# Will this change to a Trainium2 kernel pass its check?

The kernel runs 3 model parts in a row (bertb, ebf, cerebras) on the 8 cores of one Trainium2 chip. It is written with Tile and Bass and kept as a source tree under src/, which a build step joins into one file. The check builds it, runs it in the instruction-level simulator with the race detector on, and compares the outputs with a reference. The source before the change passes.

## The change

~~~diff
--- a/src/cerebras/fold.py
+++ b/src/cerebras/fold.py
@@ -7,9 +7,9 @@
     b = column("cerebras_b_a")
     k.nc.vector.tensor_copy(k.t["ba2"][:], k.t["vec"][:, b : b + 12]).then_inc(k.s.dve, 1)
     return n._replace(dve=n.dve + 1)
-def keys_queries(k, n, bank):
+def keys_queries(k, n, dve, bank):
     nc, s, t = k.nc, k.s, k.t
-    nc.tensor.wait_ge(s.dve, n.dve)
+    nc.tensor.wait_ge(s.dve, dve)
     for j, name in enumerate("qk"):
         w = k.u[f"cerebras_{name}"]
         stream.arrived(nc.tensor, s, w)
--- a/src/ebf/mlp.py
+++ b/src/ebf/mlp.py
@@ -1,5 +1,5 @@
 from src.common import hidden, norm, stream, transpose
-from src.common.mm import accumulate, cols, halves, pair, warm
+from src.common.mm import accumulate, cols, halves, pair
 from src.common.types import ACT
 from src.common.vec import column
 from src.ebf.config import D, EPS, OWN
@@ -15,7 +15,6 @@
     return n._replace(dve=n.dve + 4, pool=n.pool + 2, act=n.act + 1)
 def turn(k, n, dve):
     nc, s, t = k.nc, k.s, k.t
-    warm(k, 2, 8)
     nc.tensor.wait_ge(s.dve, dve)
     transpose.to_psum(nc, s, k.arena, t["xhat2"], t["ident"], OWN, (0, 1))
     outs = [t["h2T"][:, c, :] for c in range(6)]
--- a/src/schedule.py
+++ b/src/schedule.py
@@ -108,9 +108,10 @@
     n = merge.project(k, n)
     n = merge.emit(k, n)
     n = fold.bias_column(k, n)
+    column = n.dve
     n = mlp.norm_m(k, n)
     normed = n.dve
-    n = fold.keys_queries(k, n, 3)
+    n = fold.keys_queries(k, n, column, 3)
     n = mlp.turn(k, n, normed)
     before_up = n
     mlp.up(k, n, n.dve)
~~~

## Review

The change lets keys_queries wait for a DVE count taken before mlp.norm_m, and drops warm(k, 2, 8) from mlp.turn. This look opens src/schedule.py: what stands before and after the changed lines, and which counts are passed on?

~~~text
$ cat -n src/schedule.py | sed -n '60,139p'
60	    cer_load.columns(k, pid)
61	    ebf_load.position_bias(k)
62	    n = project.frames(k, n)
63	    n = project.emit(k, n)
64	    n = project.half_of_b(k, n)
65	    n = attend_order.emit(k, n)
66	    n = ffn.pads(k, n)
67	    n = mix.send_segs(k, n)
68	    n = mix.send_rest(k, n)
69	    padded = n.pool
70	    n = ffn.zero_rows(k, n)
71	    load.late_sync(k)
72	    ebf_load.rows(k, n.pool)
73	    ffn.residual(k)
74	    n = vec.transpose(nc, s, n, k.arena, t["vec_rows"], t["ident"], t["vec"], 4)
75	    n = ffn.project(k, n, padded)
76	    stream.load(nc, s, [u for u in k.u.values() if 0 < u.after <= ebf_plan.PE_ATTEND])
77	    projected = n.pe
78	    n = norms.norm_a(k, n)
79	    exchange.grant(k, "kv_free", pe=projected)
80	    normed = n.dve
81	    n = taps.gate(k, n)
82	    n = taps.merge(k, n)
83	    before_up = n
84	    ffn.up(k, n, normed)
85	    n = ffn.down(k, before_up)
86	    n = norms.norm_m1(k, n, bertb_plan.PE_DOWN + 1)
87	    return taps.select(k, n)
88	def ebf(k, n, pid):
89	    n = norm_in.emit(k, n)
90	    n = ebf_project.keys(k, n)
91	    n = ebf_project.values(k, n)
92	    ebf_project.send(k, n)
93	    n = taps.prob_rows(k, n)
94	    n = norms.norm_m0(k, n, bertb_plan.PE_END)
95	    output.send(k, n)
96	    exchange.grant(k, "hand_free", dve=n.dve)
97	    n = gate.up(k, n)
98	    n = ebf_project.queries(k, n)
99	    queries = n
100	    n = gate.scale(k, n)
101	    ebf_attend.begin(k, queries._replace(pe=n.pe))
102	    n = gate.gains(k, n)
103	    n = taps.late_pads(k, n)
104	    n = ebf_attend.emit(k, n)
105	    n = cer_load.zero(k, n)
106	    cer_load.rows(k, n, pid)
107	    stream.load(k.nc, k.s, [u for u in k.u.values() if u.after > ebf_plan.PE_ATTEND])
108	    n = merge.project(k, n)
109	    n = merge.emit(k, n)
110	    n = fold.bias_column(k, n)
111	    n = mlp.norm_m(k, n)
112	    normed = n.dve
113	    n = fold.keys_queries(k, n, 3)
114	    n = mlp.turn(k, n, normed)
115	    before_up = n
116	    mlp.up(k, n, n.dve)
117	    n = fold.weights(k, n, "kq", ebf_plan.PE_NORM_M + 1)
118	    n = mlp.down(k, before_up._replace(dve=n.dve))
119	    n = hand.norm_rows(k, n)
120	    normed = n.dve
121	    n = fold.values(k, n, 1)
122	    n = hand.send(k, n, normed)
123	    n = fold.weights(k, n, "v", ebf_plan.PE_HAND + 1)
124	    exchange.grant(k, "cer_free", dve=n.dve)
125	    ebf_output.send(k, n)
126	    exchange.collect(k, "out0", output.SENDS, k.s.done[0], k.dram["y0"])
127	    exchange.close(k, n, k.s.done[0])
128	    return n
129	def cerebras(k, n, pid):
130	    n = cer_load.masks(k, n)
131	    cer_load.residual(k, pid)
132	    n = cer_project.emit(k, n)
133	    n = cer_attend.emit(k, n)
134	    n = cer_out.emit(k, n)
135	    n = cer_mlp.emit(k, n)
136	    exchange.collect(k, "out1", ebf_output.SENDS, k.s.done[1], k.dram["y1"])
137	    for i in range(2):
138	        n = cer_mlp.total(k, n, i)
139	        cer_output.send(k, n, i)
~~~

The change alters the wait at the head of keys_queries in src/cerebras/fold.py. This look opens that file: which tiles and banks does keys_queries read and write, and which semaphores does it wait for or raise?

~~~text
$ cat -n src/cerebras/fold.py | sed -n '1,70p'
1	from src.cerebras.plan import B_V
2	from src.common import stream
3	from src.common.mm import accumulate, cols
4	from src.common.types import ALU
5	from src.common.vec import column
6	def bias_column(k, n):
7	    b = column("cerebras_b_a")
8	    k.nc.vector.tensor_copy(k.t["ba2"][:], k.t["vec"][:, b : b + 12]).then_inc(k.s.dve, 1)
9	    return n._replace(dve=n.dve + 1)
10	def keys_queries(k, n, bank):
11	    nc, s, t = k.nc, k.s, k.t
12	    nc.tensor.wait_ge(s.dve, n.dve)
13	    for j, name in enumerate("qk"):
14	        w = k.u[f"cerebras_{name}"]
15	        stream.arrived(nc.tensor, s, w)
16	        for a in range(2):
17	            ps = k.arena.bank(bank, 128, 1, 2 * j + a)
18	            op = accumulate(nc, ps, [(w.tensor[:, c, 128 * a : 128 * a + 128], t["ba2"][:, c : c + 1]) for c in range(12)])
19	    op.then_inc(s.pe, 1)
20	    nc.vector.wait_ge(s.pe, n.pe + 1)
21	    bias = t["vec"][:, column("cerebras_b_q") : column("cerebras_b_k") + 2]
22	    nc.vector.tensor_tensor(t["bqk2"][:], k.arena.bank(bank, 128, 4), bias, ALU.add).then_inc(s.dve, 1)
23	    return n._replace(pe=n.pe + 1, dve=n.dve + 1)
24	def values(k, n, bank):
25	    nc, s, t = k.nc, k.s, k.t
26	    w = k.u["cerebras_v"]
27	    stream.arrived(nc.tensor, s, w)
28	    row = k.arena.bank(bank, 1, 256)
29	    accumulate(nc, row, [(t["ba2"][:, c : c + 1], w.tensor[:, c, :]) for c in range(12)]).then_inc(s.pe, 1)
30	    nc.vector.wait_ge(s.first["row2"], 64)
31	    nc.vector.wait_ge(s.pe, n.pe + 1)
32	    b_v = t["rows2"][0:1, B_V : B_V + 256]
33	    nc.vector.tensor_tensor(b_v, row, b_v, ALU.add).then_inc(s.dve, 1)
34	    return n._replace(pe=n.pe + 1, dve=n.dve + 1)
35	def weights(k, n, names, pe):
36	    nc, s = k.nc, k.s
37	    gain = cols(k.t["vec"], column("cerebras_g_a"), 12)
38	    nc.vector.wait_ge(s.pe, pe)
39	    for j, name in enumerate(names):
40	        w, dve = k.u[f"cerebras_{name}"].tensor, n.dve + 12 * j
41	        for c in range(6):
42	            nc.vector.tensor_scalar(w[:, c], w[:, c], gain[c], None, ALU.mult).then_inc(s.dve, 1)
43	        for c in range(6):
44	            nc.vector.wait_ge(s.dve, dve + c + 1)
45	            nc.vector.scalar_tensor_tensor(w[:, c], w[:, c + 6], gain[c + 6], w[:, c], ALU.mult, ALU.add).then_inc(s.dve, 1)
46	    return n._replace(dve=n.dve + 12 * len(names))
~~~

The change removes the warm call from turn in src/ebf/mlp.py. This look opens that file: what do norm_m and turn read, write, wait for and raise, and in which PSUM banks?

~~~text
$ cat -n src/ebf/mlp.py | sed -n '1,75p'
1	from src.common import hidden, norm, stream, transpose
2	from src.common.mm import accumulate, cols, halves, pair, warm
3	from src.common.types import ACT
4	from src.common.vec import column
5	from src.ebf.config import D, EPS, OWN
6	from src.ebf.plan import B_DOWN
7	def norm_m(k, n):
8	    nc, s, t = k.nc, k.s, k.t
9	    x = pair(k.arena, 4, OWN)
10	    nc.vector.wait_ge(s.pe, n.pe)
11	    norm.stats(nc, s, n.dve, n.pool, x, t["stat"], OWN, 0, EPS, t["par"], shift=False)
12	    norm.apply(nc, s, n.dve + 3, n.pool + 2, halves(t["xhat2"][:]), x, t["stat"], OWN, 0)
13	    nc.scalar.wait_ge(s.dve, n.dve + 4)
14	    nc.scalar.copy(halves(t["x2"][:]), x).then_inc(s.act, 1)
15	    return n._replace(dve=n.dve + 4, pool=n.pool + 2, act=n.act + 1)
16	def turn(k, n, dve):
17	    nc, s, t = k.nc, k.s, k.t
18	    warm(k, 2, 8)
19	    nc.tensor.wait_ge(s.dve, dve)
20	    transpose.to_psum(nc, s, k.arena, t["xhat2"], t["ident"], OWN, (0, 1))
21	    outs = [t["h2T"][:, c, :] for c in range(6)]
22	    gain, bias = cols(t["vec"], column("ebf_g_m"), 6), cols(t["vec"], column("ebf_b_m"), 6)
23	    nc.vector.wait_ge(s.pe, n.pe + 1)
24	    transpose.out_dve(nc, s, k.arena, outs, gain, bias, OWN, 0)
25	    nc.scalar.wait_ge(s.pe, n.pe + 2)
26	    transpose.out_act(nc, s, k.arena, outs, gain, bias, OWN, 1)
27	    return n._replace(dve=n.dve + 3, act=n.act + 3, pe=n.pe + 2)
28	def up(k, n, dve):
29	    nc, s, t = k.nc, k.s, k.t
30	    bias = cols(t["vec"], column("ebf_b_mup"), 12)
31	    nc.tensor.wait_ge(s.dve, dve)
32	    nc.tensor.wait_ge(s.act, n.act)
33	    for h in range(12):
34	        w = k.u[f"ebf_up{h // 6}"]
35	        if h % 6 == 0:
36	            stream.arrived(nc.tensor, s, w)
37	        ps, free = k.arena.bank(h % 4, 128, OWN), (s.act, n.act + h - 3) if h >= 4 else None
38	        weights = lambda c: w.tensor[:, c, 128 * (h % 6) : 128 * (h % 6) + 128]
39	        pairs = [(weights(c), t["h2T"][:, c, :]) for c in range(6)]
40	        hidden.chunk(k, ps, pairs, free, n.pe + h + 1, t["hid1T"][:, h, 0:OWN], ACT.Silu, bias[h])
41	    return n._replace(pe=n.pe + 12, act=n.act + 12)
42	def down(k, n):
43	    nc, s, t = k.nc, k.s, k.t
44	    for b in range(2):
45	        ps = pair(k.arena, 6, 128)[:, b]
46	        part = slice(384 * b, 384 * b + 384)
47	        accumulate(nc, ps, [(t["ident"][0:OWN, :], t["x2"][:, part])], stop=False)
48	        accumulate(nc, ps, [(t["ones"][:, 0:128], t["rows1"][:, B_DOWN + 384 * b : B_DOWN + 384 * b + 384])], start=False, stop=False)
49	    for h in range(12):
50	        w = k.u[f"ebf_down{h // 6}"]
51	        if h % 6 == 0:
52	            stream.arrived(nc.tensor, s, w)
53	        nc.tensor.wait_ge(s.act, n.act + h + 1)
54	        for b in range(2):
55	            op = accumulate(nc, pair(k.arena, 6, 128)[:, b], [(t["hid1T"][:, h, :], w.tensor[:, h % 6, 384 * b : 384 * b + 384])], start=False, stop=h == 11)
56	    op.then_inc(s.pe, 1)
57	    n = n._replace(pe=n.pe + 12, act=n.act + 12)
58	    nc.vector.wait_ge(s.pe, n.pe + 1)
59	    nc.vector.tensor_copy(t["y1"][:, 0:384], pair(k.arena, 6, OWN)[:, 0]).then_inc(s.dve, 1)
60	    nc.scalar.wait_ge(s.pe, n.pe + 1)
61	    nc.scalar.copy(t["y1"][:, 384:], pair(k.arena, 6, OWN)[:, 1]).then_inc(s.act, 1)
62	    return n._replace(pe=n.pe + 1, dve=n.dve + 1, act=n.act + 1)
~~~

src/schedule.py lines 108 to 114 put merge.project, merge.emit and bias_column ahead; fold.py line 17 takes bank 3 for the matmuls of line 18, and mlp.py line 9 takes pair 4, which norm_m reads. Hazards: bank 3's earlier readers losing their wait; ba2 and streamed weights; warm's bank 2. Who else lies in bank 3 before keys_queries: which lines under src/ebf take a bank or pair from the arena, and with which bank numbers?

~~~text
$ grep -rnE arena src/ebf
src/ebf/norm_in.py:13:    transpose.to_psum(nc, s, k.arena, t["xhat"], t["ident"], LOC, (0, 1))
src/ebf/norm_in.py:19:        transpose.out_dve(nc, s, k.arena, outs, gain, bias, LOC, 0)
src/ebf/norm_in.py:20:        transpose.out_act(nc, s, k.arena, outs, gain, bias, LOC, 1)
src/ebf/hand.py:21:        op = nc.tensor.transpose(k.arena.bank16(0, 128, m, m * c), t["xhat3"][:, 128 * c : 128 * c + 128], t["ident"][0:m, 0:m])
src/ebf/hand.py:24:    nc.vector.tensor_copy(t["hand_own"][:].rearrange("p c q -> p (c q)"), k.arena.bank16(0, 128, 6 * m)).then_inc(s.dve, 1)
src/ebf/mlp.py:9:    x = pair(k.arena, 4, OWN)
src/ebf/mlp.py:20:    transpose.to_psum(nc, s, k.arena, t["xhat2"], t["ident"], OWN, (0, 1))
src/ebf/mlp.py:24:    transpose.out_dve(nc, s, k.arena, outs, gain, bias, OWN, 0)
src/ebf/mlp.py:26:    transpose.out_act(nc, s, k.arena, outs, gain, bias, OWN, 1)
src/ebf/mlp.py:37:        ps, free = k.arena.bank(h % 4, 128, OWN), (s.act, n.act + h - 3) if h >= 4 else None
src/ebf/mlp.py:45:        ps = pair(k.arena, 6, 128)[:, b]
src/ebf/mlp.py:55:            op = accumulate(nc, pair(k.arena, 6, 128)[:, b], [(t["hid1T"][:, h, :], w.tensor[:, h % 6, 384 * b : 384 * b + 384])], start=False, stop=h == 11)
src/ebf/mlp.py:59:    nc.vector.tensor_copy(t["y1"][:, 0:384], pair(k.arena, 6, OWN)[:, 0]).then_inc(s.dve, 1)
src/ebf/mlp.py:61:    nc.scalar.copy(t["y1"][:, 384:], pair(k.arena, 6, OWN)[:, 1]).then_inc(s.act, 1)
src/ebf/project.py:16:        ps = k.arena.bank(2 + m % 2, 128, LOC)
src/ebf/project.py:35:        ps = pair(k.arena, 6, 128)[:, b]
src/ebf/project.py:40:    nc.vector.tensor_copy(t["value_own"][:, 0:384], pair(k.arena, 6, OWN)[:, 0]).then_inc(s.dve, 1)
src/ebf/project.py:42:    nc.scalar.copy(t["value_own"][:, 384:], pair(k.arena, 6, OWN)[:, 1]).then_inc(s.act, 1)
src/ebf/project.py:65:        ps, free = k.arena.bank(6 + m % 2, 128, LOC), (s.act, n.act + m - 1) if m >= 2 else None
src/ebf/merge.py:14:        op = nc.tensor.transpose(k.arena.bank16(c // 3, 128, LOC, LOC * (c % 3)), t["mixn"][0:LOC, 128 * c : 128 * c + 128], t["ident"][0:LOC, 0:LOC])
src/ebf/merge.py:19:    nc.vector.tensor_copy(flat(0), k.arena.bank16(0, 128, 3 * LOC)).then_inc(s.dve, 1)
src/ebf/merge.py:21:    nc.scalar.copy(flat(1), k.arena.bank16(1, 128, 3 * LOC)).then_inc(s.act, 1)
src/ebf/merge.py:28:        ps = k.arena.bank(2 + m % 3, 128, MID)
src/ebf/merge.py:48:        ps = pair(k.arena, 4, 128)[:, b]
src/ebf/merge.py:55:            op = accumulate(nc, k.arena.bank(g, 128, OWN, OWN * (c % 4)), [(t["dg3"][:, c, j, :], x[:, :, j : j + 32]) for j in range(3)])
src/ebf/merge.py:60:            nc.scalar.copy(out, k.arena.bank(g, 128, 4 * OWN).rearrange("p (c q) -> p c q", c=4)).then_inc(s.act, 1)
src/ebf/merge.py:63:            nc.vector.tensor_copy(out, k.arena.bank(g, 128, 4 * OWN).rearrange("p (c q) -> p c q", c=4)).then_inc(s.dve, 1)
src/ebf/merge.py:73:            op = accumulate(nc, pair(k.arena, 4, 128)[:, b], [(t["mT"][:, c, :], w[:, 384 * b : 384 * b + 384])], start=False, stop=c == 11)
src/ebf/gate.py:23:        ps, free = k.arena.bank(i % 4, 128, LOC), (s.act, n.act + i - 3) if i >= 4 else None
src/ebf/gate.py:33:    accumulate(k.nc, k.arena.bank(4, 128, LOC), [(ones, k.t["uT"][:, c, :]) for c in range(12)]).then_inc(k.s.pe, 1)
src/ebf/gate.py:39:    nc.vector.tensor_scalar(t["mean_g"][:], k.arena.bank(4, 128, LOC), 1.0 / CH, None, ALU.mult).then_inc(s.dve, 1)
src/ebf/gate.py:47:    var = k.arena.bank(5, LOC, 1)
src/ebf/gate.py:58:    rstd = k.arena.bank(4, 128, LOC)
src/ebf/plan.py:3:from src.common import arena as A
src/ebf/plan.py:23:def tensors(arena):
src/ebf/plan.py:24:    diagonals = A.table(arena, A.DIAG, A.WORK, [("dg7", [128, 12, 7, 128], BF16, 0), ("dg3", [128, 12, 3, 128], BF16, 21504)])
src/ebf/plan.py:26:        arena, A.WORK, A.END,
src/ebf/conv.py:11:        op = accumulate(nc, k.arena.bank(bank, 128, MID, MID * (c % 4)), [(t["dg7"][:, c, j, :], u[:, :, j : j + NEAR]) for j in range(TAPS)])
src/ebf/conv.py:16:    conv = k.arena.bank(bank, 128, 4 * MID).rearrange("p (c g q) -> p c g q", c=4, g=3)
src/ebf/conv.py:26:        op = accumulate(nc, k.arena.bank(bank, 128, MID, MID * (m % 3)), [(w(c), t["gated"][:, c, :]) for c in range(12)])
(47 lines in all)
~~~

The grep showed merge taking banks 2 + m % 3 and g. Hazards: bank 3 overwritten before merge's readers end; a pe count reached early releasing loads; warm's bank 2. What do merge.project and merge.emit wait for and raise?

~~~text
$ cat -n src/ebf/merge.py | sed -n '1,80p'
1	from src.common import stream, tables
2	from src.common.mm import accumulate, cols, pair
3	from src.common.types import ACT, ALU
4	from src.common.vec import column
5	from src.ebf import conv
6	from src.ebf.config import LOC, MID, OWN, near
7	from src.ebf.plan import B_MERGE
8	def project(k, n):
9	    nc, s, t = k.nc, k.s, k.t
10	    w = k.u["ebf_o"]
11	    bias = cols(t["vec"], column("ebf_b_o"), 6)
12	    nc.tensor.wait_ge(s.dve, n.dve)
13	    for c in range(6):
14	        op = nc.tensor.transpose(k.arena.bank16(c // 3, 128, LOC, LOC * (c % 3)), t["mixn"][0:LOC, 128 * c : 128 * c + 128], t["ident"][0:LOC, 0:LOC])
15	        if c % 3 == 2:
16	            op.then_inc(s.pe, 1)
17	    flat = lambda b: t["mixT1"][:, 3 * b : 3 * b + 3, :].rearrange("p c q -> p (c q)")
18	    nc.vector.wait_ge(s.pe, n.pe + 1)
19	    nc.vector.tensor_copy(flat(0), k.arena.bank16(0, 128, 3 * LOC)).then_inc(s.dve, 1)
20	    nc.scalar.wait_ge(s.pe, n.pe + 2)
21	    nc.scalar.copy(flat(1), k.arena.bank16(1, 128, 3 * LOC)).then_inc(s.act, 1)
22	    conv.project(k, n.pe + 2, n.dve, 1, 5)
23	    stream.arrived(nc.tensor, s, w)
24	    nc.tensor.wait_ge(s.dve, n.dve + 1)
25	    nc.tensor.wait_ge(s.act, n.act + 1)
26	    for m in range(6):
27	        free = (s.act if m % 2 == 0 else s.dve, n.act + 1 + (m - 2) // 2 if m % 2 == 0 else n.dve + 4 + (m - 1) // 2) if m >= 3 else None
28	        ps = k.arena.bank(2 + m % 3, 128, MID)
29	        weights = lambda c: w.tensor[:, c, 128 * m : 128 * m + 128]
30	        accumulate(nc, ps, [(weights(c), near(t["mixT1"][:, c, :])) for c in range(6)], after=free).then_inc(s.pe, 1)
31	        dst, pe = t["pairT"][:, m, :], n.pe + 3 + m + 1
32	        if m % 2:
33	            nc.scalar.wait_ge(s.pe, pe)
34	            nc.scalar.activation(out=dst, in_=ps, func=ACT.Identity, bias=bias[m]).then_inc(s.act, 1)
35	        else:
36	            nc.vector.wait_ge(s.pe, pe)
37	            nc.vector.tensor_scalar(dst, ps, bias[m], None, ALU.add).then_inc(s.dve, 1)
38	    nc.vector.wait_ge(s.dve, n.dve + 7)
39	    nc.vector.wait_ge(s.act, n.act + 4)
40	    for side, edge in ((2, slice(0, 1)), (3, slice(MID - 1, MID))):
41	        nc.vector.tensor_scalar(t["pairT"][:, :, edge], t["pairT"][:, :, edge], t["par"][:, side : side + 1], None, ALU.mult).then_inc(s.dve, 1)
42	    return n._replace(pe=n.pe + 9, dve=n.dve + 9, act=n.act + 4)
43	def emit(k, n):
44	    nc, s, t = k.nc, k.s, k.t
45	    nc.tensor.wait_ge(s.dve, n.dve)
46	    nc.tensor.wait_ge(s.act, n.act)
47	    for b in range(2):
48	        ps = pair(k.arena, 4, 128)[:, b]
49	        part = slice(384 * b, 384 * b + 384)
50	        accumulate(nc, ps, [(t["sel"][:], t["y0b"][:, part])], stop=False)
51	        accumulate(nc, ps, [(t["ones"][:, 0:128], t["rows1"][:, B_MERGE + 384 * b : B_MERGE + 384 * b + 384])], start=False, stop=False)
52	    for g in range(3):
53	        for c in range(4 * g, 4 * g + 4):
54	            x = t["pairT"][:, c, :].rearrange("p (g q) -> p g q", g=3)
55	            op = accumulate(nc, k.arena.bank(g, 128, OWN, OWN * (c % 4)), [(t["dg3"][:, c, j, :], x[:, :, j : j + 32]) for j in range(3)])
56	        op.then_inc(s.pe, 1)
57	        out = t["mT"][:, 4 * g : 4 * g + 4, 0:OWN]
58	        if g % 2:
59	            nc.scalar.wait_ge(s.pe, n.pe + g + 1)
60	            nc.scalar.copy(out, k.arena.bank(g, 128, 4 * OWN).rearrange("p (c q) -> p c q", c=4)).then_inc(s.act, 1)
61	        else:
62	            nc.vector.wait_ge(s.pe, n.pe + g + 1)
63	            nc.vector.tensor_copy(out, k.arena.bank(g, 128, 4 * OWN).rearrange("p (c q) -> p c q", c=4)).then_inc(s.dve, 1)
64	    nc.tensor.wait_ge(s.pool, n.pool)
65	    tables.load(k, tables.SILU)
66	    for i in range(2):
67	        stream.arrived(nc.tensor, s, k.u[f"ebf_merge{i}"])
68	    for c in range(12):
69	        if c % 4 == 0:
70	            nc.tensor.wait_ge(s.act if c == 4 else s.dve, n.act + 1 if c == 4 else n.dve + 1 + c // 8)
71	        w = k.u[f"ebf_merge{c // 6}"].tensor[:, c % 6]
72	        for b in range(2):
73	            op = accumulate(nc, pair(k.arena, 4, 128)[:, b], [(t["mT"][:, c, :], w[:, 384 * b : 384 * b + 384])], start=False, stop=c == 11)
74	    op.then_inc(s.pe, 1)
75	    return n._replace(pe=n.pe + 4, dve=n.dve + 2, act=n.act + 1)
~~~

keys_queries raises pe once, and that increment may now come before norm_m ends. Which pe counts, offsets and units does src/ebf/plan.py set?

~~~text
$ cat -n src/ebf/plan.py | sed -n '1,80p'
1	from concourse import bass
2	from src.bertb import plan as before
3	from src.common import arena as A
4	from src.common.stream import Unit, by_chunks
5	from src.common.types import BF16, F32
6	from src.ebf.config import D, LOC, MID, OWN
7	PE_NORM = before.PE_END
8	PE_KEYS = PE_NORM + 2
9	PE_VALUES = PE_KEYS + 6
10	PE_GATE = PE_VALUES + 2
11	PE_QUERIES = PE_GATE + 26
12	PE_SCALE = PE_QUERIES + 6
13	PE_ATTEND = PE_SCALE + 1
14	PE_PROJECT = PE_ATTEND + 6
15	PE_MERGE = PE_PROJECT + 9
16	PE_NORM_M = PE_MERGE + 4
17	PE_UP = PE_NORM_M + 3
18	PE_DOWN = PE_UP + 12
19	PE_HAND = PE_DOWN + 1
20	PE_END = PE_HAND + 2
21	B_V, B_MERGE, B_DOWN = 0, 768, 1536
22	PB = 1552
23	def tensors(arena):
24	    diagonals = A.table(arena, A.DIAG, A.WORK, [("dg7", [128, 12, 7, 128], BF16, 0), ("dg3", [128, 12, 3, 128], BF16, 21504)])
25	    return diagonals | A.table(
26	        arena, A.WORK, A.END,
27	        [
28	            ("rows1", [128, 2304], BF16, 0),
29	            ("mixn", [128, D], BF16, 4608),
30	            ("mixT1", [128, 6, LOC], BF16, 6144),
31	            ("aT", [128, 12, LOC], BF16, 9632),
32	            ("uT", [128, 12, LOC], BF16, 12512),
33	            ("cT", [128, 12, LOC], BF16, 15392),
34	            ("sq", [128, 12, LOC], BF16, 18272),
35	            ("mean_g", [128, LOC], F32, 21152),
36	            ("var_g", [LOC, 2], F32, 21632),
37	            ("diag_g", [LOC, LOC], F32, 27840),
38	            ("gated", [128, 12, MID], BF16, 22112),
39	            ("pairT", [128, 12, MID], BF16, 24576),
40	            ("mT", [128, 12, 128], BF16, 15392),
41	            ("ones_f", [128, 128], F32, 74592),
42	            ("prob", [128, 2, D], BF16, 29344),
43	            ("probT", [128, 2, 6, 128], BF16, 32416),
44	            ("key_all", [128, 8, 6, OWN], BF16, 35648),
45	            ("value_all", [128, 6, D], BF16, 44864),
46	            ("xhat", [LOC, D], BF16, 54080),
47	            ("haT", [128, 6, LOC], BF16, 55616),
48	            ("hgT", [128, 6, LOC], BF16, 57056),
49	            ("key_own", [128, 6, OWN], BF16, 58496),
50	            ("value_own", [OWN, D], BF16, 59648),
51	            ("qT", [128, 6, 128], BF16, 61184),
52	            ("x2", [OWN, D], BF16, 65792),
53	            ("xhat2", [OWN, D], BF16, 67328),
54	            ("h2T", [128, 6, OWN], BF16, 68864),
55	            ("hid1T", [128, 12, 128], BF16, 18464),
56	            ("y1", [OWN, D], BF16, 61184),
57	            ("hand_all", [128, 8, 6, 32], BF16, 62720),
58	            ("max_sum", [LOC, 24], F32, 28320),
59	            ("sel", [LOC, 128], BF16, 74336),
60	            ("ha_own", [128, 6, 128], BF16, 68672),
61	            ("xhat3", [32, D], BF16, 54080),
62	            ("hand_own", [128, 6, 32], BF16, 58496),
63	        ],
64	    )
65	def units(ins, pbpad, pid):
66	    w = lambda name, c0, c1: ins[f"ebf_w_{name}"][:, c0:c1].rearrange("(k p) n -> p k n", p=128)
67	    rows = lambda name, r0, r1: ins[f"ebf_w_{name}"][r0:r1, :].rearrange("(k p) n -> p k n", p=128)
68	    out = [
69	        Unit("ebf_k", [128, 6, D], by_chunks(w("k", 0, D), 3), PE_VALUES),
70	        Unit("ebf_v", [128, 6, D], by_chunks(w("v", 0, D), 3), PE_GATE),
71	    ]
72	    for b, done in ((2, 6), (3, 12), (0, 19), (1, 26)):
73	        out.append(Unit(f"ebf_in{b}", [128, 6, D], by_chunks(w("in", D * b, D * b + D), 3), PE_GATE + done))
74	    out.append(Unit("ebf_q", [128, 6, D], by_chunks(w("q", 0, D), 3), PE_SCALE))
75	    for b in range(2):
76	        window = lambda q: bass.AP(pbpad, pid * -32 + (736 - 256 * (2 - q) + 6 * b * PB), [[1, 40], [PB, 6], [1, D]])
77	        parts = [(slice(40 * q, 40 * q + 40), window(q)) for q in range(3)]
78	        out.append(Unit(f"ebf_bias{b}", [LOC, 6, D], parts[0:2], PE_ATTEND + 2 + 4 * b, parts[2]))
79	    for b in range(2):
80	        out.append(Unit(f"ebf_out{b}", [128, 6, D], by_chunks(rows("out", D * b, D * b + D), 3), PE_PROJECT + 3))
~~~

fold.py line 1 imports from src/cerebras/plan.py. Which tiles and units does that file place, in which table, and with which release counts?

~~~text
$ cat -n src/cerebras/plan.py | sed -n '1,80p'
1	from concourse import bass
2	from src.common import arena as A
3	from src.common.stream import Unit, by_chunks
4	from src.common.types import BF16, F32
5	from src.cerebras.config import COLS, D, HID, T
6	from src.ebf import plan as before
7	PE_PROJECT = before.PE_END
8	PE_ATTEND = PE_PROJECT + 6
9	PE_OUT = PE_ATTEND + 9
10	PE_NORM = PE_OUT + 2
11	PE_SUM = PE_NORM + 24
12	PE_END = PE_SUM + 2
13	B_V, B_O, B_DOWN = 0, 256, 448
14	FROM_BEFORE = ("ident", "ones", "vec", "par", "stat", "hand_all", "rows2", "bqk2")
15	def early(arena):
16	    return A.table(
17	        arena, A.WORK, A.END,
18	        [
19	            ("rows2", [128, 640], BF16, 9632),
20	            ("ba2", [128, 12], BF16, 35488),
21	            ("bqk2", [128, 4], F32, 35520),
22	        ],
23	    )
24	def tensors(arena):
25	    return A.table(
26	        arena, A.WORK, A.END,
27	        [
28	            ("hx", [128, 6, T], BF16, 0),
29	            ("kc", [128, 2, T], BF16, 10912),
30	            ("qa2", [128, T], BF16, 11936),
31	            ("qb_raw", [128, T], BF16, 12448),
32	            ("qb2", [128, 128], BF16, 12960),
33	            ("vc", [128, 2, T], BF16, 13216),
34	            ("mask", [128, 3, T], BF16, 28448),
35	            ("prob2", [128, 3, T], BF16, 14240),
36	            ("prob2T", [128, 3, 2, 128], BF16, 15776),
37	            ("mix_own", [128, 384], BF16, 17312),
38	            ("xs2", [128, 2, COLS], BF16, 18080),
39	            ("row_own", [128, 2, COLS + 12], BF16, 18848),
40	            ("soft", [128, 8], F32, 19680),
41	            ("mix_all", [128, 8, 384], BF16, 19712),
42	            ("row_all", [128, 8, 2, COLS + 12], BF16, 25856),
43	            ("xhat4", [128, 2, D], BF16, 32416),
44	            ("y2_all0", [128, D], BF16, 32416),
45	            ("y2_all1", [128, D], BF16, 35488),
46	            ("h4T", [128, 12, T], BF16, 38560),
47	            ("hid4T", [128, 6, T], BF16, 44704),
48	            ("part", [128, 2, D], BF16, 47776),
49	            ("sum_all", [128, 8, 2, COLS], BF16, 53920),
50	            ("y2", [128, 2, COLS], BF16, 60064),
51	        ],
52	    )
53	def units(ins, pid):
54	    heads = slice(None)
55	    out = []
56	    for i, name in enumerate("kqv"):
57	        w = ins[f"cerebras_w_{name}"]
58	        a = w[:, bass.ds(pid % 2 * 256, 128)].rearrange("(k p) n -> p k n", p=128)
59	        b = w[:, 128:256].rearrange("(k p) n -> p k n", p=128)
60	        parts = [((heads, heads, slice(0, 128)), a), ((heads, heads, slice(128, 256)), b)]
61	        out.append(Unit(f"cerebras_{name}", [128, 12, 256], parts, PE_PROJECT + 2 * i + 2))
62	    rows = lambda name: ins[f"cerebras_w_{name}"][:, :].rearrange("(k p) n -> p k n", p=128)
63	    out.append(Unit("cerebras_o", [128, 12, COLS], by_chunks(rows("o"), 6), PE_NORM))
64	    for b in range(2):
65	        out.append(Unit(f"cerebras_up{b}", [128, 6, HID], by_chunks(rows("up")[:, 6 * b : 6 * b + 6], 3), PE_SUM))
66	    for b in range(2):
67	        out.append(Unit(f"cerebras_down{b}", [128, 6, 768], by_chunks(rows("down")[:, :, 768 * b : 768 * b + 768], 3), PE_SUM))
68	    return out
~~~

fold.py line 2 imports src/common/stream.py, and schedule.py line 107 calls its load. How does load use a unit's release count, and which semaphore does arrived wait for?

~~~text
$ cat -n src/common/stream.py | sed -n '1,60p'
1	from typing import NamedTuple
2	from src.common.arena import BASE, N_SLOT, SLOT
3	from src.common.sems import N_LOAD
4	from src.common.types import BF16
5	class Unit(NamedTuple):
6	    name: str
7	    shape: list
8	    halves: list
9	    done: int
10	    third: tuple = ()
11	def by_chunks(source, k):
12	    rows = slice(None)
13	    return [((rows, slice(0, k)), source[:, 0:k]), ((rows, slice(k, None)), source[:, k:])]
14	class Placed(NamedTuple):
15	    name: str
16	    tensor: object
17	    number: int
18	    halves: list
19	    after: int
20	    third: tuple
21	def place(arena, units):
22	    out = {}
23	    for u, unit in enumerate(units):
24	        assert len(unit.halves) == 2, unit.name
25	        t = arena.place(unit.name, unit.shape, BF16, BASE + u % N_SLOT * SLOT)
26	        out[unit.name] = Placed(unit.name, t, u, unit.halves, units[u - N_SLOT].done if u >= N_SLOT else 0, unit.third)
27	    return out
28	def load(nc, s, units):
29	    for p in units:
30	        if p.after:
31	            nc.sync.wait_ge(s.pe, p.after)
32	        if p.number >= N_LOAD:
33	            nc.sync.wait_ge(s.load[p.number % N_LOAD], 32 * (p.number // N_LOAD))
34	        for index, source in p.halves:
35	            nc.sync.dma_start(out=p.tensor[index], in_=source).then_inc(s.load[p.number % N_LOAD], 16)
36	        if p.third:
37	            nc.sync.dma_start(out=p.tensor[p.third[0]], in_=p.third[1]).then_inc(s.first[p.name], 16)
38	def arrived(engine, s, p):
39	    engine.wait_ge(s.load[p.number % N_LOAD], 32 * (p.number // N_LOAD + 1))
40	    if p.third:
41	        engine.wait_ge(s.first[p.name], 16)
~~~

mlp.py line 2 imports accumulate, warm, pair and halves from src/common/mm.py. Does warm raise a semaphore, which tile and bank does it touch, and which banks does pair span?

~~~text
$ cat -n src/common/mm.py | sed -n '1,25p'
1	def accumulate(nc, out, pairs, start=True, stop=True, after=None):
2	    for i, (lhsT, rhs) in enumerate(pairs):
3	        op = nc.tensor.matmul(out, lhsT, rhs, start=start and i == 0, stop=stop and i == len(pairs) - 1)
4	        if after and i == 0:
5	            op.wait_op(after[0], after[1], "sem-ge")
6	    return op
7	def warm(k, bank, n):
8	    for _ in range(n):
9	        k.nc.tensor.matmul(k.arena.bank(bank, 128, 512), k.t["ident"][:], k.t["ones"][:], start=True, stop=True)
10	def pair(arena, bank, m):
11	    return arena.bank(bank, m, 1024).rearrange("p (b x) -> p b x", b=2)[:, :, 0:384]
12	def halves(ap):
13	    return ap.rearrange("p (b x) -> p b x", b=2)
14	def cols(vec, first, n):
15	    return [vec[:, first + i : first + i + 1] for i in range(n)]
~~~

src/common/norm.py holds stats and apply, both used by norm_m. Which engines run them, which counts do they wait for, and do they touch ba2 or PSUM beyond the pair?

~~~text
$ cat -n src/common/norm.py | sed -n '1,45p'
1	from src.common.types import ACT, ALU
2	MEAN, VAR, RSTD, SHIFT = 12, 13, 14, 15
3	REGION = 16
4	def stats(nc, s, dve, pool, x, stat, m, base, eps, par, shift=True):
5	    st = stat[0:m, base : base + 12].rearrange("p (a b) -> p a b", a=2)
6	    for i in range(2):
7	        nc.vector.bn_stats(out=st[:, i, :], in_=x[:, i, :]).then_inc(s.dve, 1)
8	    nc.vector.wait_ge(s.dve, dve + 2)
9	    nc.vector.bn_aggr(out=stat[0:m, base + MEAN : base + VAR + 1], in_=st).then_inc(s.dve, 1)
10	    rstd(nc, s, dve + 3, pool, stat, m, base, eps, par)
11	    if shift:
12	        shift_op(nc, s, pool + 2, stat, m, base)
13	def rstd(nc, s, dve, pool, stat, m, base, eps, par):
14	    col = lambda c: stat[0:m, base + c : base + c + 1]
15	    nc.gpsimd.wait_ge(s.dve, dve)
16	    nc.gpsimd.tensor_scalar(col(VAR), col(VAR), eps, None, ALU.add).then_inc(s.pool, 1)
17	    nc.gpsimd.wait_ge(s.pool, pool + 1)
18	    nc.gpsimd.tensor_tensor(col(RSTD), col(VAR), par[0:m, 4:5], ALU.pow).then_inc(s.pool, 1)
19	def shift_op(nc, s, pool, stat, m, base):
20	    col = lambda c: stat[0:m, base + c : base + c + 1]
21	    nc.gpsimd.wait_ge(s.pool, pool)
22	    nc.gpsimd.tensor_scalar(col(SHIFT), col(MEAN), col(RSTD), -1.0, ALU.mult, ALU.mult).then_inc(s.pool, 1)
23	def apply(nc, s, dve, pool, out, x, stat, m, base):
24	    col = lambda c: stat[0:m, base + c : base + c + 1]
25	    nc.vector.wait_ge(s.dve, dve)
26	    nc.vector.wait_ge(s.pool, pool)
27	    nc.vector.tensor_scalar(out, x, col(MEAN), col(RSTD), ALU.subtract, ALU.mult).then_inc(s.dve, 1)
28	def normalize(nc, s, out, x, stat, m, base):
29	    col = lambda c: stat[0:m, base + c : base + c + 1]
30	    nc.scalar.activation(out=out, in_=x, func=ACT.Identity, bias=col(SHIFT), scale=col(RSTD)).then_inc(s.act, 1)
~~~

mm.py's pair calls arena.bank, and stream.py line 2 imports from src/common/arena.py. How are the banks laid out, and which ranges do A.DIAG, A.WORK and A.END mark?

~~~text
$ cat -n src/common/arena.py | sed -n '1,60p'
1	from src.common.types import BF16, F32, U8
2	BASE = 16512
3	SLOT = 9216
4	N_SLOT = 11
5	CONST = BASE + N_SLOT * SLOT
6	CONST_BYTES = 4096
7	DIAG = CONST + CONST_BYTES
8	DIAG_BYTES = 30720
9	WORK = DIAG + DIAG_BYTES
10	END = 229344
11	BANK = 512
12	class Arena:
13	    def __init__(self, nc, stack):
14	        self.nc = nc
15	        stack.enter_context(nc.sbuf_tensor("slab", [128, END - BASE], U8))
16	        self.psum = nc.alloc_psum_tensor("psum", [128, 8 * BANK], F32)
17	        self.psum16 = self.psum[:].bitcast(BF16)
18	    def place(self, name, shape, dtype, offset):
19	        assert BASE <= offset and offset % 32 == 0, (name, offset)
20	        return self.nc.alloc_sbuf_tensor_at(name, shape, dtype, offset=offset)
21	    def bank(self, b, rows, cols, lo=0, row0=0):
22	        return self.psum[row0 : row0 + rows, b * BANK + lo : b * BANK + lo + cols]
23	    def bank16(self, b, rows, cols, lo=0):
24	        return self.psum16[0:rows, 2 * b * BANK + lo : 2 * b * BANK + lo + cols]
25	def table(arena, base, limit, rows):
26	    out = {}
27	    for name, shape, dtype, offset in rows:
28	        size = 4 if dtype == F32 else 2
29	        for n in shape[1:]:
30	            size *= n
31	        assert base + offset + size <= limit, (name, base + offset + size, limit)
32	        out[name] = arena.place(name, shape, dtype, base + offset)
33	    return out
~~~

Unit done counts release slots through stream.py line 31; merge.py lines 45, 46 make PE wait for merge.project's readers. mm.py shows warm raising no semaphore and writing the given bank. src/ebf/plan.py is unread after line 80: which units follow, with which done counts, above all PE_NORM_M + 1?

~~~text
$ cat -n src/ebf/plan.py | sed -n '80,110p'
80	        out.append(Unit(f"ebf_out{b}", [128, 6, D], by_chunks(rows("out", D * b, D * b + D), 3), PE_PROJECT + 3))
81	    out.append(Unit("ebf_o", [128, 6, D], by_chunks(w("o", 0, D), 3), PE_MERGE))
82	    for b in range(2):
83	        out.append(Unit(f"ebf_merge{b}", [128, 6, D], by_chunks(rows("merge", D * b, D * b + D), 3), PE_NORM_M))
84	    for b in range(2):
85	        out.append(Unit(f"ebf_up{b}", [128, 6, D], by_chunks(w("mup", D * b, D * b + D), 3), PE_UP + 6 * b + 6))
86	    for b in range(2):
87	        out.append(Unit(f"ebf_down{b}", [128, 6, D], by_chunks(rows("mdown", D * b, D * b + D), 3), PE_HAND))
88	    return out
~~~

plan.py releases show PE_NORM_M and PE_UP + 6 * b + 6, not PE_NORM_M + 1. norm.py shows stats and apply on DVE and gpsimd, with the pair in x. keys_queries uses bank 3 and norm_m banks 4 and 5. The open point is the exact detector rule. Does the check pass?

## Verdict

1. keys_queries on PE waits for the dve count after bias_column instead of norm_m's, four higher; turn loses warm(k, 2, 8).
2. ba2: fold.py line 8 writes it on DVE and raises dve to exactly the count now awaited; norm_m's increments on the vector queue come later.
3. Bank 3: its readers in merge.project are ACT (m = 1) and DVE (m = 4). PE waits for both at merge.py lines 45 and 46. merge.emit uses banks 0 to 2 and pair 4; norm_m reads pair 4, thus banks 4 and 5. PE in bank 3 shares no bank with it.
4. Early pe count PE_NORM_M + 1: fold.weights waits for it on DVE, behind norm_m. The unit done counts read in both plans hold no PE_NORM_M + 1. A wait for PE_NORM_M is met by merge.emit, as before.
5. xhat2: turn still waits for normed; banks 0 and 1 were drained at merge.py line 70. mlp.up waits for dve and act before bank 3 is overwritten.
6. warm raised no semaphore and wrote bank 2; up writes it afresh.
7. A weaker wait adds no cycle. The heaviest risk, bank 3, is closed; the detector's exact semaphore rule was not read and stays open, weighed as small.

Forecast: passes.

## The check

~~~text
tile_stack_bertb_ebf_cerebras.py: 48 modules, 2147 lines
Relative error of output 0 in the simulator: 3.541e-03
Relative error of output 1 in the simulator: 5.658e-03
Relative error of output 2 in the simulator: 6.468e-03
1 passed
~~~

## What the pass rests on

The kernel passed, with relative errors of 3.541e-03, 5.658e-03 and 6.468e-03. Whether the pass rests on the count read after bias_column is still open. Those lines do not settle it, so this patch lowers the awaited count by the one increment of bias_column. Does the check then report PE's read of ba2 in fold.py line 18?

The wait of keys_queries for the dve count after bias_column orders PE's read of ba2 (fold.py line 18) behind the DVE copy that writes it (line 8). One lower, the count is merge.emit's second dve increment, which PE has already awaited at merge.py line 70. The arrival of the weights is counted on load semaphores and likely orders no DVE copy. Without this wait, the race detector should report the ba2 write and the matmul's read as unordered, although the copy likely ends in time.

~~~diff
--- a/src/schedule.py
+++ b/src/schedule.py
@@ -108,7 +108,7 @@
     n = merge.project(k, n)
     n = merge.emit(k, n)
     n = fold.bias_column(k, n)
-    column = n.dve
+    column = n.dve - 1
     n = mlp.norm_m(k, n)
     normed = n.dve
     n = fold.keys_queries(k, n, column, 3)
~~~

Likely a data race: the build should succeed, and the run should end with a RaceCondition on ba2 between the DVE copy at src/cerebras/fold.py line 8 and the PE matmul at line 18.

~~~text
tile_stack_bertb_ebf_cerebras.py: 48 modules, 2147 lines
E   concourse.bass_interp.WorkerRaceCondition: Worker process crashed during simulation: 1 (exit code 1), 2 (exit code 1), 3 (exit code 1), 4 (exit code 1), 5 (exit code 1), 6 (exit code 1), 7 (exit code 1), 8 (exit code 1)
E   Worker 1 raised bass_rust.RaceCondition: Single-core race (core 0)
E   READ(timed_kernel/ba2_171) without proper synchronization with prior op WRITE(timed_kernel/ba2_171) which is DVE instruction #228, but this READ is only synchronized with DVE instructions through #227.
E   Prior Instruction I-3753 : DVE TensorCopy out=[dt.bfloat16@timed_kernel/ba2_171_set:[[12, 128], [1, 12]]] in=[dt.float32@timed_kernel/vec_97_set+304:[[384, 128], [1, 12]]]  update:S[dve]++1 layer=timed_kernel
E   Current Instruction I-3770 :  PE Matmult wait:S[load5]>=128 out=[dt.float32@psum_set+1536:[[4096, 128], [1, 1]]] in=[dt.bfloat16@timed_kernel/ba2_171_set:[[12, 128], [1, 1]], dt.bfloat16@timed_kernel/cerebras_q_245_set:[[3072, 128], [1, 128]]] start_tensor_calc=True stop_tensor_calc=False tile_size=(128, 128) tile_position=(0, 0)  layer=timed_kernel
E   Prior WRITE AP: PhysicalAccessPattern(ap=[[12, 128], [1, 12]], offset=0, dtype=dt.bfloat16, dynamic_ap_info=None, memref='timed_kernel/ba2_171', memsetref='timed_kernel/ba2_171_set', shape_register=None, bass_ap=None)
E   Current READ AP: PhysicalAccessPattern(ap=[[12, 128], [1, 1]], offset=0, dtype=dt.bfloat16, dynamic_ap_info=None, memref='timed_kernel/ba2_171', memsetref='timed_kernel/ba2_171_set', shape_register=None, bass_ap=None)
E   Shadow view of prior WRITE:2158
E   Shadow view of current READ:2183
E   Prior Instruction Traceback:
E     File "test_sim_stack_bertb_ebf_cerebras.py", line 1161, in test_tile_stack_bertb_ebf_cerebras
E       _rtest()
E     File "test_sim_stack_bertb_ebf_cerebras.py", line 867, in test_tile_stack_bertb_ebf_cerebras
E       _ret = tile_stack_bertb_ebf_cerebras_kernel(tc, ins, outs)
E     File "src/main.py:15, in tile_stack_bertb_ebf_cerebras_kernel
E       schedule__run(tc, ins, outs)
E     File "src/schedule.py:40, in schedule__run
E       n = schedule__ebf(k, n, pid)
E     File "src/schedule.py:110, in schedule__ebf
E       n = cerebras_fold__bias_column(k, n)
E     File "src/cerebras/fold.py:8, in cerebras_fold__bias_column
E       k.nc.vector.tensor_copy(k.t["ba2"][:], k.t["vec"][:, b : b + 12]).then_inc(k.s.dve, 1)
E   Current Instruction Traceback:
E     File "test_sim_stack_bertb_ebf_cerebras.py", line 1161, in test_tile_stack_bertb_ebf_cerebras
E       _rtest()
E     File "test_sim_stack_bertb_ebf_cerebras.py", line 867, in test_tile_stack_bertb_ebf_cerebras
E       _ret = tile_stack_bertb_ebf_cerebras_kernel(tc, ins, outs)
E     File "src/main.py:15, in tile_stack_bertb_ebf_cerebras_kernel
E       schedule__run(tc, ins, outs)
E     File "src/schedule.py:40, in schedule__run
E       n = schedule__ebf(k, n, pid)
E     File "src/schedule.py:114, in schedule__ebf
E       n = cerebras_fold__keys_queries(k, n, column, 3)
E     File "src/cerebras/fold.py:18, in cerebras_fold__keys_queries
E       op = common_mm__accumulate(nc, ps, [(w.tensor[:, c, 128 * a : 128 * a + 128], t["ba2"][:, c : c + 1]) for c in range(12)])
E     File "src/common/mm.py:3, in common_mm__accumulate
E       op = nc.tensor.matmul(out, lhsT, rhs, start=start and i == 0, stop=stop and i == len(pairs) - 1)
E   caused by RuntimeError: in instruction I-3770: OpDebugInfo(OpDebugInfoData { op_name: None, tensorizer_id: None, filename: Some("tile_stack_bertb_ebf_cerebras.py"), lineno: Some(47), bass_funcname: Some("common_mm__accumulate"), kernel_name: Some("test_tile_stack_bertb_ebf_cerebras:timed_kernel"), 
E   (The other workers' errors are in this exception's `raised`, and on stderr.)
1 failed
~~~

## Why

In src/schedule.py, the changed kernel takes the dve count right after fold.bias_column, and keys_queries makes PE wait for it. That count includes the increment of the DVE copy that writes ba2 (src/cerebras/fold.py line 8), so PE's matmuls at line 18 read ba2 behind that write. The try that lowered the count by one bears this out: it ended in a RaceCondition, with PE's read synchronized with DVE only through instruction #227 while the write was #228. The runs do not isolate the use of bank 3 beside norm_m's pair in banks 4 and 5, or the removal of warm. In these runs, the kernel held where PE's wait covered the increment of the copy into ba2, and failed where it stopped one short.

Read before the verdict: src/schedule.py:60-139, src/cerebras/fold.py:1-70, src/ebf/mlp.py:1-75, src/ebf/merge.py:1-80, src/ebf/plan.py:1-80, src/cerebras/plan.py:1-80, src/common/stream.py:1-60, src/common/mm.py:1-25, src/common/norm.py:1-45, src/common/arena.py:1-60, src/ebf/plan.py:80-110.
